# Will this change to a Trainium2 kernel pass its check?

The kernel runs 3 model parts in a row (fnetb, mingru, cerebras) on the 8 cores of one Trainium2 chip. It is written with Tile and Bass and kept as a source tree under src/, which a build step joins into one file. The check builds it, runs it in the instruction-level simulator with the race detector on, and compares the outputs with a reference. The source before the change passes.

## The change

~~~diff
--- a/src/cerebras/finish.py
+++ b/src/cerebras/finish.py
@@ -1,9 +1,6 @@
 from concourse import mybir
-from src.common import consts
 from src.common.tick import wait
 A = mybir.AluOpType
-def load(core):
-    consts.put(core, core.late, core.ACT, [("end_bias", consts.row(core, "cerebras_b_down"))])
 def finish(core):
     c, mem, out = core, core.mem, core.bank[4][:, 0:192]
     c.links.scatter(c.links.parts, mem["parts"][:], mem["partial"][:])
--- a/src/cerebras/prepare.py
+++ b/src/cerebras/prepare.py
@@ -1,7 +1,4 @@
-from src.common import consts
 from src.common.tick import wait
-def load(core):
-    consts.put(core, core.late, core.ACT, [("v_bias", consts.row(core, "cerebras_b_v")), ("o_bias", consts.row(core, "cerebras_b_o"))])
 def build(core):
     c, V, mem = core, core.DVE, core.mem
     V.memset(mem["ones32"][:], 1.0)
--- a/src/common/columns.py
+++ b/src/common/columns.py
@@ -12,11 +12,12 @@
             self.first[name] = self.n
             self.rows.append((self.n, source))
             self.n += source.shape[0] // 128
-    def load(self):
+    def loads(self):
+        return [lambda at=at, source=source: self.load(at, source) for at, source in self.rows]
+    def load(self, at, source):
         c, vecs = self.core, self.core.mem["vecs"]
-        for at, source in self.rows:
-            n = source.shape[0] // 128
-            c.small.by(c.ACT.dma_start(out=vecs[at : at + n, :], in_=source.rearrange("(r p) -> r p", p=128)), 16)
+        n = source.shape[0] // 128
+        c.small.by(c.SP.dma_start(out=vecs[at : at + n, :], in_=source.rearrange("(r p) -> r p", p=128)), 16)
         c.holds(c.small, vecs)
     def build(self):
         c, mem, n = self.core, self.core.mem, self.n
--- a/src/common/consts.py
+++ b/src/common/consts.py
@@ -18,8 +18,7 @@
     c.holds(c.dve, *c.names("ident32", "ident", "ones"))
 def row(core, name):
     return core.ins[name].rearrange("(o d) -> o d", o=1)
-def put(core, tick, eng, pairs):
-    for name, source in pairs:
-        tick.by(eng.dma_start(out=core.mem[name][:], in_=source), 16)
-        core.holds(tick, core.mem[name])
+def put(core, name, vector):
+    core.late.by(core.SP.dma_start(out=core.mem[name][:], in_=row(core, vector)), 16)
+    core.holds(core.late, core.mem[name])
 
--- a/src/common/stream.py
+++ b/src/common/stream.py
@@ -10,9 +10,10 @@
         self.core, self.landed = core, [Tick(core.tc, f"load{i}") for i in range(SEMS)]
         self.rows, self.loads, self.by_name, self.next, self.head, self.issued = [], [], {}, 0, 0, 0
         self.flying = []
+        self.depth = DEPTH
     def list(self, rows):
         for row in rows:
-            if len(row) != 4:
+            if callable(row) or len(row) != 4:
                 self.rows.append(row)
                 continue
             name, source, shape, units = row
@@ -27,10 +28,15 @@
         c = self.core
         for _ in range(min(most, len(self.rows) - self.next)):
             row = self.rows[self.next]
-            if isinstance(row, tuple) and len(row) == 1:
+            if callable(row):
+                row()
+            elif row == ("slow",):
+                self.depth = 1
+            elif isinstance(row, tuple) and len(row) == 1:
                 if row[0] not in c.marks:
                     return
                 wait(c.SP, *c.marks[row[0]])
+                self.depth = DEPTH
             elif isinstance(row, tuple):
                 if row[4] not in c.free:
                     return
@@ -43,8 +49,8 @@
                 return
             self.next += 1
     def hold(self):
-        if len(self.flying) >= DEPTH:
-            wait(self.core.SP, *self.flying[-DEPTH])
+        if len(self.flying) >= self.depth:
+            wait(self.core.SP, *self.flying[-self.depth])
     def ring_load(self, load):
         c, i = self.core, self.issued
         over = [x for x in self.loads[:i] if x.at < load.at + load.units - UNITS and x.at + x.units > load.at - UNITS]
--- a/src/fnetb/tables.py
+++ b/src/fnetb/tables.py
@@ -1,5 +1,5 @@
 from concourse import bass
-from src.common import consts, ring
+from src.common import ring
 from src.common.tick import wait
 def load(core):
     c, mem, ins = core, core.mem, core.ins
@@ -16,10 +16,6 @@
         c.holds(c.table[2 * i + 1], mem["x_cols"])
     c.table[4].by(c.SP.dma_start(out=mem["x_rows"][:], in_=ins["fnetb_x"][bass.ds(pid * 128, 128), :]), 16)
     c.holds(c.table[4], mem["x_rows"])
-def load_rows(core):
-    rows = (("gain_row", "fnetb_g_b0"), ("bias_row", "fnetb_b_b0"), ("down_bias", "fnetb_b_m0down"))
-    for name, source in rows:
-        consts.put(core, core.late, core.ACT, [(name, consts.row(core, source))])
 def spread_rows(core):
     c, mem = core, core.mem
     wait(c.PE, *c.late.now)
--- a/src/mingru/biases.py
+++ b/src/mingru/biases.py
@@ -1,10 +1,7 @@
 from concourse import mybir
-from src.common import consts
 from src.common.tick import wait
 from src.mingru.config import F_BIAS, OPEN
 A = mybir.AluOpType
-def load(core):
-    consts.put(core, core.late, core.ACT, [("out_bias", consts.row(core, "mingru_b_o"))])
 def build(core):
     c, out = core, core.mem["forget_bias"]
     cols = c.columns.span(F_BIAS, 0, 6)
--- a/src/plan.py
+++ b/src/plan.py
@@ -11,13 +11,20 @@
     core.columns.list(fnetb_config.COLUMNS + mingru_config.COLUMNS + cerebras_config.COLUMNS)
 def stream(core):
     ins, values = core.ins, core.mem["values"]
-    keys = lambda first, last: cerebras.keys(ins, first, last)
-    early, later = (lambda a, b: cerebras.values(ins, values, a, b, "values, first half")), (lambda a, b: cerebras.values(ins, values, a, b, "values, second half"))
-    up, down, sides, gated, heads = fnetb.up(ins), fnetb.down(ins), mingru.sides(ins), mingru.up(ins), cerebras.heads(ins)
-    rows = fnetb.tables(ins) + up[:4] + keys(0, 2) + [("pair0",)] + up[4:] + down[:3] + [("shared0",)]
-    rows += down[3:] + keys(2, 7) + [("pair1",)] + mingru.gates(ins) + sides[:3] + [("shared1",)]
-    rows += sides[3:] + keys(7, 10) + early(0, 6) + [("ends",)] + early(6, 8) + keys(10, 13) + gated[:2] + [("pair2",)]
-    rows += gated[2:] + mingru.down(ins) + [("shared2",)] + keys(13, 16) + heads[:6] + later(8, 10) + [("pair3",)]
-    rows += [("rows",)] + heads[6:] + later(10, 16) + cerebras.dense(ins)
+    slow, keys = [("slow",)], lambda first, last: cerebras.keys(ins, first, last)
+    early = lambda a, b: cerebras.values(ins, values, a, b, "values, first half")
+    later = lambda a, b: cerebras.values(ins, values, a, b, "values, second half")
+    vectors = (("gain_row", "fnetb_g_b0"), ("bias_row", "fnetb_b_b0"), ("down_bias", "fnetb_b_m0down"), ("out_bias", "mingru_b_o"))
+    vectors += (("v_bias", "cerebras_b_v"), ("o_bias", "cerebras_b_o"), ("end_bias", "cerebras_b_down"))
+    small = core.columns.loads() + [lambda v=v: consts.put(core, *v) for v in vectors]
+    tables, up, down, gates, sides = fnetb.tables(ins), fnetb.up(ins), fnetb.down(ins), mingru.gates(ins), mingru.sides(ins)
+    gated, gated_down, heads, dense = mingru.up(ins), mingru.down(ins), cerebras.heads(ins), cerebras.dense(ins)
+    rows = [*tables, *small[:3], *up[:1], *small[3:7], *up[1:2], *small[7:11], *up[2:3], *small[11:16], *up[3:4], *small[16:], *up[4:]]
+    rows += [*keys(0, 2), *slow, *down[:2], ("pair0",), *down[2:6], *slow, *keys(2, 3), ("shared0",)]
+    rows += [*keys(3, 7), *gates[:5], *early(0, 2), *gates[5:], *sides[:2], *slow, *sides[2:4], ("pair1",)]
+    rows += [*sides[4:], *keys(7, 10), *early(2, 6), *slow, *early(6, 8), ("shared1",)]
+    rows += [*keys(10, 13), *gated[:2], *slow, *keys(13, 15), ("ends",)]
+    rows += [*gated[2:], *gated_down, *slow, *keys(15, 16), ("pair2",), *heads[:4], *slow, *heads[4:6], ("shared2",)]
+    rows += [*heads[6:], *later(8, 16), *dense[:1], *slow, *dense[1:3], ("pair3",), *dense[3:5], *slow, *dense[5:7], ("rows",), *dense[7:]]
     core.stream.list(rows)
 
--- a/src/schedule.py
+++ b/src/schedule.py
@@ -32,10 +32,6 @@
 def fnet_layer(c):
     consts.load(c)
     tables.load(c)
-    c.columns.load()
-    tables.load_rows(c)
-    biases.load(c)
-    prepare.load(c)
     c.stream.pump()
     consts.build(c)
     c.rank = c.DVE.partition_id()
@@ -146,7 +142,6 @@
     preload.preload(c, F.Gelu_apprx_tanh)
     mix.exchange(c, mixed)
 def dense_part(c, gathers):
-    last.load(c)
     output.exchange(c, output.project(c))
     c.holds(c.pool, *gathers)
     c.stream.pump()
~~~

## Review

The diff moves the small vector loads from the ACT queue into rows of the SP stream, so the semaphores late and small, and the places that wait on them, decide much. Which lines of src/ set, increment or wait on late, small, the stream pump, the marks and the columns build?

~~~text
$ grep -rnE '\.late\b|\.small\b|late =|stream\.|\.marks|columns\.(load|build|span|list)|def holds|tables\.|biases\.|prepare\.|last\.' src
src/schedule.py:21:        c.marks[f"pair{e}"], c.marks[f"shared{e}"] = (c.links.pair[e], 16), (c.links.shared[e], 16)
src/schedule.py:22:    c.marks["ends"] = (c.links.ends, 16)
src/schedule.py:34:    tables.load(c)
src/schedule.py:35:    c.columns.load()
src/schedule.py:36:    tables.load_rows(c)
src/schedule.py:37:    biases.load(c)
src/schedule.py:38:    prepare.load(c)
src/schedule.py:39:    c.stream.pump()
src/schedule.py:54:    c.columns.build()
src/schedule.py:55:    biases.build(c)
src/schedule.py:59:    c.stream.pump()
src/schedule.py:63:    c.stream.pump()
src/schedule.py:73:    tables.spread_rows(c)
src/schedule.py:76:    c.stream.pump()
src/schedule.py:97:    c.stream.pump()
src/schedule.py:100:    c.stream.pump()
src/schedule.py:108:    c.stream.pump()
src/schedule.py:111:    c.stream.pump()
src/schedule.py:122:    c.marks["rows"] = (c.pool, v)
src/schedule.py:128:    prepare.build(c)
src/schedule.py:131:    c.stream.pump()
src/schedule.py:134:        c.stream.pump()
src/schedule.py:142:    c.stream.pump()
src/schedule.py:149:    last.load(c)
src/schedule.py:152:    c.stream.pump()
src/schedule.py:155:    last.finish(c)
src/common/core.py:12:        self.first, self.small, self.late = (Tick(tc, n) for n in ("first", "small", "late"))
src/common/core.py:20:        self.listed = [self.pe, self.act, self.dve, self.pool, self.first, self.small, self.late, *self.cached]
src/common/core.py:21:        self.listed += self.table + self.stream.landed
src/common/core.py:22:        self.together = [self.first, self.small, self.late, *self.table]
src/common/core.py:24:        self.marks = {}
src/common/core.py:30:    def holds(self, tick, *tensors):
src/common/stream.py:31:                if row[0] not in c.marks:
src/common/stream.py:33:                wait(c.SP, *c.marks[row[0]])
src/common/columns.py:19:            c.small.by(c.ACT.dma_start(out=vecs[at : at + n, :], in_=source.rearrange("(r p) -> r p", p=128)), 16)
src/common/columns.py:20:        c.holds(c.small, vecs)
src/common/columns.py:23:        wait(c.PE, *c.small.now)
src/fnetb/down.py:4:    w = [c.stream.use(f"fdown{k}") for k in range(6)]
src/fnetb/down.py:15:            wait(c.PE, *c.late.now)
src/fnetb/down.py:20:        c.stream.free(*(f"fdown{k}" for k in range(6)))
(78 lines in all)
~~~

The list was cut at 40 of 78 lines, but it showed stream.pump at src/schedule.py:39 before columns.build at line 54, and waits on small.now (columns.py:23) and late.now (down.py:15). Which marks exist before the first pump at line 39, and in what order do pumps, loads and builds run?

~~~text
$ cat -n src/schedule.py | sed -n '1,80p'
1	from concourse import mybir
2	from src import plan, stores
3	from src.cerebras import dense, finish as last, heads, intake, mix, out as output, prepare, scores, weights, widen
4	from src.cerebras.keys import BANKS, Keys
5	from src.common import consts, norm, preload, sums
6	from src.common.arena import BF
7	from src.common.core import Core
8	from src.common.flip import flip
9	from src.common.tick import wait, waits
10	from src.common.warm import warm
11	from src.fnetb import angles, columns, config as fnetb, down, finish, tables, tokens, up
12	from src.mingru import biases, carry, config as mingru, gates, out, sides, trail, up as gated
13	F = mybir.ActivationFunctionType
14	def run(tc, ins, outs):
15	    c = Core(tc, ins, outs)
16	    plan.place(c)
17	    plan.stream(c)
18	    c.turned, c.keys = [], Keys(c)
19	    gathers = [c.nc.dram_tensor(f"gather{i}", [1024, 768], BF) for i in (0, 1)]
20	    for e in range(4):
21	        c.marks[f"pair{e}"], c.marks[f"shared{e}"] = (c.links.pair[e], 16), (c.links.shared[e], 16)
22	    c.marks["ends"] = (c.links.ends, 16)
23	    with c.section("all layers"):
24	        fnet_layer(c)
25	        gates_part(c, gathers[0])
26	        gated_part(c)
27	        attention(c, hand_over(c), gathers[1])
28	        dense_part(c, gathers)
29	    for out, gathered in zip(outs, gathers):
30	        stores.store(c, out[:, :], gathered[:, :])
31	    stores.store(c, outs[2][:, :], c.mem["all_y"][:].rearrange("p r d -> p (r d)"))
32	def fnet_layer(c):
33	    consts.load(c)
34	    tables.load(c)
35	    c.columns.load()
36	    tables.load_rows(c)
37	    biases.load(c)
38	    prepare.load(c)
39	    c.stream.pump()
40	    consts.build(c)
41	    c.rank = c.DVE.partition_id()
42	    warm(c, 36)
43	    c.links.greet()
44	    preload.prepare(c)
45	    angles.turn(c, 0)
46	    angles.turn(c, 1)
47	    for k in range(8):
48	        if k + 2 < 8:
49	            angles.turn(c, k + 2)
50	        tokens.add(c, k)
51	    ready = tokens.evacuate(c)
52	    sums.send(c, 0, columns.product(c, 1, ready))
53	    columns.product(c, 0, ready)
54	    c.columns.build()
55	    biases.build(c)
56	    preload.preload(c, F.Gelu_apprx_tanh)
57	    c.keys.flip("aa")
58	    summed = sums.receive(c, 0)
59	    c.stream.pump()
60	    xt = c.mem["xt0"]
61	    ready = turn_over(c, 0, summed, fnetb.EPS, True, xt, fnetb.GAIN, fnetb.BIAS, flips="aaaa")
62	    hid = up.up(c, xt, ready)
63	    c.stream.pump()
64	    sums.send(c, 1, down.product(c, 1, xt, hid))
65	    down.product(c, 0, xt, hid)
66	def turn_over(c, e, ready, eps, centred, xt, gain, bias=None, keep=None, flips=""):
67	    pieces = norm.halves(c)
68	    v = norm.stats(c, pieces, eps, centred, ready, keep)
69	    c.keys.flip(flips)
70	    return sums.share(c, e, xt, flip(c, xt, norm.scale(c, pieces, centred, v), gain, bias))
71	def gates_part(c, gather):
72	    mem = c.mem
73	    tables.spread_rows(c)
74	    c.keys.flip("aaaa")
75	    summed = sums.receive(c, 1)
76	    c.stream.pump()
77	    v = norm.stats(c, norm.halves(c), fnetb.EPS, True, summed)
78	    kept = finish.rows(c, v)
79	    c.keys.flip("aaaaaaa")
80	    v = finish.mean_square(c, kept, mingru.EPS)
~~~

The marks pair0 to shared3 and ends are set at src/schedule.py:20-22, before the first pump at line 39, while "rows" comes only at line 122; columns.build is at 54. Given the diff's stream hunks, where does pump stop or return, what feeds flying, and what does a depth of 1 make hold wait for?

~~~text
$ cat -n src/common/stream.py | sed -n '1,80p'
1	from src.common.arena import REGION
2	from src.common.tick import Tick, wait, waits
3	UNIT, UNITS, SEMS, DEPTH = 1536, REGION["ring"][1] // 1536, 24, 6
4	class Load:
5	    def __init__(self, name, source, shape, units, at):
6	        self.name, self.source, self.shape, self.units, self.at = name, source, shape, units, at
7	        self.tensor, self.landed, self.ready, self.freed = None, None, 0, None
8	class Stream:
9	    def __init__(self, core):
10	        self.core, self.landed = core, [Tick(core.tc, f"load{i}") for i in range(SEMS)]
11	        self.rows, self.loads, self.by_name, self.next, self.head, self.issued = [], [], {}, 0, 0, 0
12	        self.flying = []
13	    def list(self, rows):
14	        for row in rows:
15	            if len(row) != 4:
16	                self.rows.append(row)
17	                continue
18	            name, source, shape, units = row
19	            if self.head % UNITS + units > UNITS:
20	                self.head += UNITS - self.head % UNITS
21	            load = Load(name, source, shape, units, self.head)
22	            self.head += units
23	            self.rows.append(load)
24	            self.loads.append(load)
25	            self.by_name[name] = load
26	    def pump(self, most=99):
27	        c = self.core
28	        for _ in range(min(most, len(self.rows) - self.next)):
29	            row = self.rows[self.next]
30	            if isinstance(row, tuple) and len(row) == 1:
31	                if row[0] not in c.marks:
32	                    return
33	                wait(c.SP, *c.marks[row[0]])
34	            elif isinstance(row, tuple):
35	                if row[4] not in c.free:
36	                    return
37	                self.hold()
38	                waits(c.SP, c.free[row[4]])
39	                tick = c.cached[len(self.flying) % len(c.cached)]
40	                self.flying.append((tick, tick.by(c.SP.dma_start(out=row[3], in_=row[1]), 16)))
41	                c.holds(tick, row[2])
42	            elif not self.ring_load(row):
43	                return
44	            self.next += 1
45	    def hold(self):
46	        if len(self.flying) >= DEPTH:
47	            wait(self.core.SP, *self.flying[-DEPTH])
48	    def ring_load(self, load):
49	        c, i = self.core, self.issued
50	        over = [x for x in self.loads[:i] if x.at < load.at + load.units - UNITS and x.at + x.units > load.at - UNITS]
51	        if i >= SEMS:
52	            over.append(self.loads[i - SEMS])
53	        if any(x.freed is None for x in over):
54	            return False
55	        self.hold()
56	        load.tensor = c.mem.place(load.name, "ring", load.at % UNITS * UNIT, load.shape)
57	        for x in over:
58	            wait(c.SP, c.pe, x.freed)
59	        load.landed = self.landed[i % SEMS]
60	        load.ready = load.landed.by(c.SP.dma_start(out=load.tensor[:], in_=load.source), 16)
61	        self.flying.append((load.landed, load.ready))
62	        c.holds(load.landed, load.tensor)
63	        self.issued += 1
64	        return True
65	    def use(self, name):
66	        load = self.by_name[name]
67	        assert load.tensor is not None, f"{name} has not been issued: its place is still taken"
68	        wait(self.core.PE, load.landed, load.ready)
69	        return load.tensor
70	    def free(self, *names):
71	        for name in names:
72	            load = self.by_name[name]
73	            load.freed = self.core.pe.n
74	            self.core.holds(self.core.pe, load.tensor)
~~~

Pump stops at an absent mark, at a row[4] missing from c.free, or at a ring place not yet freed (stream.py:31-43); depth 1 waits for the last flying load (47). The diff now loads end_bias, v_bias, o_bias, out_bias, gain_row, bias_row, down_bias and vecs in the first rows. Where are these tiles placed, written and read?

~~~text
$ grep -rnE 'end_bias|v_bias|o_bias|out_bias|gain_row|bias_row|down_bias|"vecs"|\.vecs|REGION' src
src/schedule.py:101:    product = lambda s: out.product(c, s, "go", 6, lambda f: (c.dve, counts[s, f]), "out_bias")
src/common/arena.py:3:REGION = {"const": (0, 7168), "keys": (7168, 49152), "values": (56320, 49152), "ring": (105472, 67584), "act": (173056, 39744)}
src/common/arena.py:12:        start, size = REGION[region]
src/common/stream.py:1:from src.common.arena import REGION
src/common/stream.py:3:UNIT, UNITS, SEMS, DEPTH = 1536, REGION["ring"][1] // 1536, 24, 6
src/common/columns.py:5:PLAN = {"cols": ("const", 1024, (128, 112), F32), "vecs": ("const", 1472, (112, 128), BF)}
src/common/columns.py:16:        c, vecs = self.core, self.core.mem["vecs"]
src/common/columns.py:24:        v = c.pe.by(c.PE.matmul(c.bank[7][:, 0:n], lhsT=mem["vecs"][0:n, :], rhs=mem["ident"][0:n, 0:n], start=True, stop=True))
src/common/columns.py:28:        c.holds(c.pe, mem["vecs"], mem["ident"], c.bank[7])
src/fnetb/down.py:16:            ins = mm(out, mem["ones"][:], mem["down_bias"][:, columns], start=False, stop=True)
src/fnetb/down.py:21:        c.holds(c.pe, xt, *c.names("ident", "ones", "down_bias"))
src/fnetb/tables.py:20:    rows = (("gain_row", "fnetb_g_b0"), ("bias_row", "fnetb_b_b0"), ("down_bias", "fnetb_b_m0down"))
src/fnetb/tables.py:33:    c.holds(c.pe, *c.names("ones", "gain_row", "bias_row"), *c.bank[4:8])
src/fnetb/tables.py:34:    c.holds(c.act, *c.names("gain_rows", "bias_rows"))
src/fnetb/plan.py:6:    "gain_rows": ("values", LATER + 6144, (128, 768), BF), "bias_rows": ("values", LATER + 7680, (128, 768), BF),
src/fnetb/plan.py:7:    "wide": ("values", LATER + 9216, (128, 768), F32), "gain_row": ("act", 23040, (1, 768), BF), "bias_row": ("act", 24576, (1, 768), BF),
src/fnetb/plan.py:8:    "down_bias": ("const", 2304, (1, 768), BF),
src/fnetb/finish.py:9:    wide, keep, gain, bias = c.names("wide", "keep", "gain_rows", "bias_rows")
src/mingru/biases.py:7:    consts.put(core, core.late, core.ACT, [("out_bias", consts.row(core, "mingru_b_o"))])
src/mingru/plan.py:10:    "forget_bias": ("const", 5376, (128, 12), F32), "out_bias": ("const", 3840, (1, 768), BF),
src/cerebras/plan.py:3:    "v_bias": ("const", 5440, (1, 384), BF), "o_bias": ("const", 6208, (1, 192), BF), "ones32": ("const", 6592, (128, 1), F32),
src/cerebras/plan.py:12:    "x_own": ("act", 28800, (128, 192), F32), "end_bias": ("act", 30368, (1, 192), BF),
src/cerebras/finish.py:6:    consts.put(core, core.late, core.ACT, [("end_bias", consts.row(core, "cerebras_b_down"))])
src/cerebras/finish.py:11:    c.PE.matmul(out, lhsT=mem["ones"][:], rhs=mem["end_bias"][:], start=True, stop=False)
src/cerebras/finish.py:19:    c.holds(c.pe, *c.names("parts", "ident", "ones", "end_bias"), c.bank[4])
src/cerebras/prepare.py:4:    consts.put(core, core.late, core.ACT, [("v_bias", consts.row(core, "cerebras_b_v")), ("o_bias", consts.row(core, "cerebras_b_o"))])
src/cerebras/heads.py:35:    c.PE.matmul(out, lhsT=mem["ones"][:, 0:64], rhs=mem["v_bias"][:], start=True, stop=False)
src/cerebras/heads.py:42:    c.holds(c.pe, *c.names("h_t", "ones", "v_bias"), c.bank[0])
src/cerebras/out.py:8:    c.PE.matmul(out, lhsT=mem["ones"][:], rhs=mem["o_bias"][:], start=False, stop=False)
src/cerebras/out.py:16:    c.holds(c.pe, *c.names("ident", "x_slice", "ones", "o_bias", "all_mix"), c.bank[0])
~~~

The placements appeared: end_bias is at act 30368 with 192 BF values, and only src/cerebras/finish.py:11 was printed as its reader, yet the change writes it among the first rows. Which other tiles are placed in the act region, and do any of them cover offsets 30368 to 30752?

~~~text
$ grep -rnE '"act",|\("act"|ACT_|"values", |"const", ' src
src/common/core.py:11:        self.pe, self.act, self.dve, self.pool = (Tick(tc, n) for n in ("pe", "act", "dve", "pool"))
src/common/shared.py:3:    "xt0": ("act", 0, (128, 2, 6, 128), BF), "xt1": ("act", 3072, (128, 2, 6, 128), BF), "hidden": ("act", 6144, (128, 12, 256), BF),
src/common/shared.py:4:    "send": ("act", 12288, (128, 768), BF), "rows": ("act", 13824, (128, 768), BF), "keep": ("act", 15360, (128, 768), BF),
src/common/shared.py:5:    **{f"recv{e}": ("act", 16896 + 1536 * e, (128, 768), BF) for e in range(4)},
src/common/shared.py:6:    "stat": ("act", 39424, (128, 8), F32), "raw": ("act", 39456, (128, 12), F32), "spare": ("act", 39520, (128, 8), F32),
src/common/shared.py:7:    "square_sums": ("act", 39552, (128, 2), F32),
src/common/consts.py:5:    "ident32": ("const", 0, (128, 128), F32), "ident": ("const", 512, (128, 128), BF), "ones": ("const", 1984, (1, 128), BF), "hello": ("const", 2240, (128, 16), BF),
src/common/columns.py:5:PLAN = {"cols": ("const", 1024, (128, 112), F32), "vecs": ("const", 1472, (112, 128), BF)}
src/fnetb/plan.py:4:    "cos_t": ("values", 0, (128, 2, 1024), BF), "sin_t": ("values", 4096, (128, 2, 1024), BF), "x_cols": ("values", 8192, (128, 8, 384), BF),
src/fnetb/plan.py:5:    "angles": ("values", 14336, (128, 8, 512), BF), "x_rows": ("values", LATER, (128, 768), BF), "mixed": ("values", LATER + 3072, (128, 3, 512), BF),
src/fnetb/plan.py:6:    "gain_rows": ("values", LATER + 6144, (128, 768), BF), "bias_rows": ("values", LATER + 7680, (128, 768), BF),
src/fnetb/plan.py:7:    "wide": ("values", LATER + 9216, (128, 768), F32), "gain_row": ("act", 23040, (1, 768), BF), "bias_row": ("act", 24576, (1, 768), BF),
src/fnetb/plan.py:8:    "down_bias": ("const", 2304, (1, 768), BF),
src/mingru/plan.py:4:    "state": ("values", LATER, (128, 6, 256), F32), "product": ("values", LATER + 6144, (128, 6, 256), F32),
src/mingru/plan.py:5:    "decay": ("values", LATER + 12288, (128, 2, 256), F32), "drop": ("values", LATER + 14336, (128, 2, 256), F32),
src/mingru/plan.py:6:    "feed": ("values", LATER + 16384, (128, 2, 256), F32), "side": ("values", LATER + 18432, (128, 6, 256), BF),
src/mingru/plan.py:7:    "trail": ("values", LATER + 21504, (128, 2, 256), BF), "last": ("values", LATER + 22528, (128, 2, 12), F32),
src/mingru/plan.py:8:    "step": ("values", LATER + 22624, (128, 12), F32), "carries": ("values", LATER + 23072, (128, 4, 12), F32),
src/mingru/plan.py:9:    "carry": ("values", LATER + 23264, (128, 2, 6), F32), "step_t": ("act", 35680, (12, 128), F32), "steps_t": ("act", 31584, (12, 8, 128), F32), "opened": ("act", 3072, (128, 2, 512), BF),
src/mingru/plan.py:10:    "forget_bias": ("const", 5376, (128, 12), F32), "out_bias": ("const", 3840, (1, 768), BF),
src/cerebras/mix.py:19:    c.holds(c.pe, *c.names("new_v", "spread", "values", "weights_t"), out)
src/cerebras/plan.py:3:    "v_bias": ("const", 5440, (1, 384), BF), "o_bias": ("const", 6208, (1, 192), BF), "ones32": ("const", 6592, (128, 1), F32),
src/cerebras/plan.py:4:    "parity": ("const", 6624, (128, 192), BF),
src/cerebras/plan.py:5:    "flipped_keys": ("keys", 0, (128, 192, 128), BF), "values": ("values", 0, (128, 96, 256), BF),
src/cerebras/plan.py:6:    "row_in": ("act", 16896, (64, 768), BF), "rows_in": ("act", 23040, (64, 768), BF), "stat_in": ("act", 39584, (64, 8), F32),
src/cerebras/plan.py:7:    "raw_in": ("act", 39616, (64, 12), F32), "all_mix": ("act", 25728, (128, 8, 192), BF), "parts": ("act", 25728, (128, 8, 192), BF),
src/cerebras/plan.py:8:    "all_x": ("act", 6144, (128, 8, 102), F32), "x_sent": ("act", 29600, (128, 102), F32), "h_t": ("act", 3072, (128, 12, 64), BF), "q_t": ("act", 4608, (128, 192), BF),
src/cerebras/plan.py:9:    "k_t": ("act", 4992, (128, 192), BF), "qk": ("act", 5376, (128, 192), F32), "new_v": ("act", 24576, (64, 384), BF),
src/cerebras/plan.py:10:    "spread": ("act", 25344, (64, 3, 64), BF), "scores": ("act", 0, (128, 192), F32), "weights": ("act", 768, (64, 384), F32),
src/cerebras/plan.py:11:    "twice": ("act", 23040, (64, 3, 2, 128), BF), "weights_t": ("act", 37728, (128, 2, 192), BF), "mix_t": ("act", 38496, (128, 192), BF),
src/cerebras/plan.py:12:    "x_own": ("act", 28800, (128, 192), F32), "end_bias": ("act", 30368, (1, 192), BF),
src/cerebras/plan.py:13:    "x_slice": ("act", 30752, (128, 192), BF), "peak": ("act", 31136, (64, 16), F32), "y_own": ("act", 31200, (128, 192), BF),
src/cerebras/plan.py:14:    "wide_rows": ("act", 31584, (128, 1536), BF), "h2_t": ("act", 0, (128, 12, 128), BF), "hidden3": ("act", 3072, (128, 6, 128), BF),
src/cerebras/plan.py:15:    "partial": ("act", 34656, (128, 1536), BF), "all_y": ("act", 0, (128, 8, 192), BF),
~~~

By the printed offsets end_bias spans 30368 to 30752 (192 values of 2 bytes); x_sent ends at 30008 (29600 plus 102 times 4) and x_slice starts at 30752, so no printed act tile overlaps it. The earlier semaphore grep printed small and late in core.together at src/common/core.py:22; what do together, holds and the sections do with these ticks?

~~~text
$ cat -n src/common/core.py | sed -n '1,70p'
1	from src.common.arena import Arena
2	from src.common.columns import Columns
3	from src.common.exchange import Links
4	from src.common.stream import Stream
5	from src.common.tick import Tick
6	class Core:
7	    def __init__(self, tc, ins, outs):
8	        self.tc, self.nc, self.ins, self.outs = tc, tc.nc, ins, outs
9	        nc = tc.nc
10	        self.PE, self.ACT, self.DVE, self.POOL, self.SP = nc.tensor, nc.scalar, nc.vector, nc.gpsimd, nc.sync
11	        self.pe, self.act, self.dve, self.pool = (Tick(tc, n) for n in ("pe", "act", "dve", "pool"))
12	        self.first, self.small, self.late = (Tick(tc, n) for n in ("first", "small", "late"))
13	        self.cached = [Tick(tc, f"cached{i}") for i in range(6)]
14	        self.table = [Tick(tc, f"table{i}") for i in range(5)]
15	        self.mem = Arena(nc)
16	        self.bank = self.mem.banks
17	        self.columns = Columns(self)
18	        self.stream = Stream(self)
19	        self.links = Links(self)
20	        self.listed = [self.pe, self.act, self.dve, self.pool, self.first, self.small, self.late, *self.cached]
21	        self.listed += self.table + self.stream.landed
22	        self.together = [self.first, self.small, self.late, *self.table]
23	        self.free = {}
24	        self.marks = {}
25	        self.evacuated = [[] for _ in range(8)]
26	        self.kept = 0
27	        self.held = {}
28	    def section(self, name):
29	        return Section(self, name)
30	    def holds(self, tick, *tensors):
31	        assert tick.n > tick.base, tick.name
32	        self.held.update({(id(t), tick.name): (tick, tick.n, t) for t in tensors})
33	    def names(self, *names):
34	        return [self.mem[n] for n in names]
35	class Section:
36	    def __init__(self, core, name):
37	        self.core, self.name = core, name
38	    def __enter__(self):
39	        c = self.core
40	        for t in c.listed:
41	            t.base, t.seen = t.n, {}
42	        self.done, c.held = {}, {}
43	        self.ctx = c.tc.tile_critical(name=self.name, done=self.done)
44	        return self.ctx.__enter__()
45	    def __exit__(self, *error):
46	        c = self.core
47	        for tick, n, t in c.held.values():
48	            n = tick.n if tick in c.together else n
49	            self.done.setdefault((tick.sem, n - tick.base), []).append(t[:])
50	        for t in c.listed:
51	            if t.n > t.base:
52	                self.done.setdefault((t.sem, t.n - t.base), [])
53	        return self.ctx.__exit__(*error)
~~~

The lines showed small and late in together, held to the full count, while cached0 to cached5 are six separate ticks outside it. stream.py:39 reuses tick len(flying) modulo 6, guarded by flying[-6]; depth 1 waits on flying[-1] alone. Which lines of src/ define the plan's row lists, their counts and the free entries?

~~~text
$ grep -rnE 'def (keys|values|heads|dense|tables|up|down|gates|sides)\(|\.free\[|\bfor [a-z, ]+ in range\(.*\)\]|return \[|cached|\.landed|flying|\.free = |COLUMNS = |arrived' src
src/schedule.py:126:def attention(c, arrived, gather):
src/schedule.py:135:    ready = intake.flip(c, intake.normalize(c, arrived))
src/schedule.py:140:    scored = scores.cached(c, c.keys, q)
src/schedule.py:145:    mixed = mix.cached(c, weights.columns(c, d, a))
src/common/sums.py:44:    return [ready, [c.links.shared[e].now]]
src/common/flip.py:30:    return [c.dve.now, c.act.now]
src/common/norm.py:7:    return [core.bank[h][:, 0:384] for h in (0, 1)]
src/common/arena.py:9:        self.banks = [nc.alloc_psum_tensor(f"bank{i}", [128, 512], F32) for i in range(8)]
src/common/core.py:13:        self.cached = [Tick(tc, f"cached{i}") for i in range(6)]
src/common/core.py:14:        self.table = [Tick(tc, f"table{i}") for i in range(5)]
src/common/core.py:20:        self.listed = [self.pe, self.act, self.dve, self.pool, self.first, self.small, self.late, *self.cached]
src/common/core.py:21:        self.listed += self.table + self.stream.landed
src/common/core.py:23:        self.free = {}
src/common/core.py:34:        return [self.mem[n] for n in names]
src/common/stream.py:7:        self.tensor, self.landed, self.ready, self.freed = None, None, 0, None
src/common/stream.py:10:        self.core, self.landed = core, [Tick(core.tc, f"load{i}") for i in range(SEMS)]
src/common/stream.py:12:        self.flying = []
src/common/stream.py:38:                waits(c.SP, c.free[row[4]])
src/common/stream.py:39:                tick = c.cached[len(self.flying) % len(c.cached)]
src/common/stream.py:40:                self.flying.append((tick, tick.by(c.SP.dma_start(out=row[3], in_=row[1]), 16)))
src/common/stream.py:46:        if len(self.flying) >= DEPTH:
src/common/stream.py:47:            wait(self.core.SP, *self.flying[-DEPTH])
src/common/stream.py:59:        load.landed = self.landed[i % SEMS]
src/common/stream.py:60:        load.ready = load.landed.by(c.SP.dma_start(out=load.tensor[:], in_=load.source), 16)
src/common/stream.py:61:        self.flying.append((load.landed, load.ready))
src/common/stream.py:62:        c.holds(load.landed, load.tensor)
src/common/stream.py:68:        wait(self.core.PE, load.landed, load.ready)
src/common/exchange.py:15:        self.pair, self.shared = ([tick(f"{n}{e}") for e in range(4)] for n in ("pair", "shared"))
src/common/exchange.py:19:        self.root = [tick(f"root{i}") for i in range(3)]
src/common/exchange.py:21:    def to_pair(self, arrived, read, theirs, mine):
src/common/exchange.py:24:            c.POOL.remote_dma(theirs, mine, arrived.sem, read.sem, **route(arm, arm.logical % 8 ^ 1))
src/common/exchange.py:25:        arrived.arrives(16)
src/common/exchange.py:28:    def gather(self, arrived, theirs, mine):
src/common/exchange.py:29:        self.broadcast(arrived, theirs, mine, repeat="R p f -> S p R f")
src/common/exchange.py:30:    def scatter(self, arrived, theirs, mine):
src/common/exchange.py:31:        self.broadcast(arrived, theirs, mine, rearrange="R p (S f) -> S p R f")
src/common/exchange.py:32:    def broadcast(self, arrived, theirs, mine, **pattern):
src/common/exchange.py:34:        G.remote_dma_broadcast_einops(theirs, mine, arrived.sem, self.cast.sem, **pattern)
src/common/exchange.py:36:        arrived.arrives(16)
src/common/exchange.py:51:    def transfer(self, arm, rank, arrived, theirs, mine):
(98 lines in all)
~~~

The list was cut at 40 of 98 lines and showed no row-list definition in src/cerebras, but it confirmed that flying is filled only at stream.py:40 and 61 among the printed lines. src/cerebras/plan.py was printed with the tile placements; does it also define keys, values, heads and dense, and how many five-part rows does each keys or values slice give?

~~~text
$ cat -n src/cerebras/plan.py | sed -n '14,70p'
14	    "wide_rows": ("act", 31584, (128, 1536), BF), "h2_t": ("act", 0, (128, 12, 128), BF), "hidden3": ("act", 3072, (128, 6, 128), BF),
15	    "partial": ("act", 34656, (128, 1536), BF), "all_y": ("act", 0, (128, 8, 192), BF),
16	}
17	def two_by_two(source):
18	    return source.rearrange("b h s e -> (b h s e)").rearrange("(q p x) -> p q x", p=128, x=256)
19	def keys(ins, first, last):
20	    source = two_by_two(ins["cerebras_k_past"])
21	    return [(f"key{i}", source[:, 6 * i : 6 * i + 6, :], (128, 6, 256), 2) for i in range(first, last)]
22	def values(ins, tensor, first, last, key):
23	    source = two_by_two(ins["cerebras_v_past"])
24	    return [(f"value{i}", source[:, 6 * i : 6 * i + 6, :], tensor, tensor[:, 6 * i : 6 * i + 6, :], key) for i in range(first, last)]
25	def heads(ins):
26	    fours = lambda name: ins[name].rearrange("(k c p) d -> k p c d", p=128, c=4)
27	    return [(f"c{n}{k}", fours(f"cerebras_w_{n}")[k], (128, 4, 384), 2) for n in "qkv" for k in range(3)]
28	def dense(ins):
29	    up = ins["cerebras_w_up"].rearrange("(k c p) d -> k p c d", p=128, c=2)
30	    down = ins["cerebras_w_down"].rearrange("(k p) d -> k p d", p=128)
31	    rows = [("co", ins["cerebras_w_o"].rearrange("(c p) d -> p c d", p=128), (128, 12, 192), 3)]
32	    return rows + [(f"cu{k}", up[k], (128, 2, 768), 2) for k in range(6)] + [(f"cd{k}", down[k], (128, 1536), 2) for k in range(6)]
~~~

Keys, heads and dense give four-part ring loads and values the five-part rows, so value0 to value15 take cached ticks; sides or keys rows loaded at depth 1 may skip a wait on a value. Which row lists do fnetb and mingru give, and which lines wait on the cached ticks or set c.free?

~~~text
$ grep -rnE 'c(ore)?\.cached|c(ore)?\.free\[|, [0-9]\) for |, [0-9]\)\]|mem\["values"\]|c\.stream\.(use|pump)' src
src/schedule.py:19:    gathers = [c.nc.dram_tensor(f"gather{i}", [1024, 768], BF) for i in (0, 1)]
src/schedule.py:39:    c.stream.pump()
src/schedule.py:59:    c.stream.pump()
src/schedule.py:63:    c.stream.pump()
src/schedule.py:76:    c.stream.pump()
src/schedule.py:81:    pieces = [mem["keep"][:, 384 * h : 384 * h + 384] for h in (0, 1)]
src/schedule.py:97:    c.stream.pump()
src/schedule.py:100:    c.stream.pump()
src/schedule.py:108:    c.stream.pump()
src/schedule.py:111:    c.stream.pump()
src/schedule.py:131:    c.stream.pump()
src/schedule.py:134:        c.stream.pump()
src/schedule.py:142:    c.stream.pump()
src/schedule.py:152:    c.stream.pump()
src/common/norm.py:7:    return [core.bank[h][:, 0:384] for h in (0, 1)]
src/common/stream.py:38:                waits(c.SP, c.free[row[4]])
src/common/stream.py:39:                tick = c.cached[len(self.flying) % len(c.cached)]
src/fnetb/down.py:4:    w = [c.stream.use(f"fdown{k}") for k in range(6)]
src/fnetb/tokens.py:29:    c.free["values, first half"] = [c.pe.now]
src/fnetb/plan.py:11:    return [(f"{t}_d", ins[f"fnetb_{t}_d"].rearrange("(c p) d -> p c d", p=128), (128, 3, 768), 3) for t in ("cos", "sin")]
src/fnetb/plan.py:14:    return [(f"fup{k}", w[128 * k : 128 * k + 128, :], (128, 1536), 2) for k in range(6)]
src/fnetb/plan.py:17:    return [(f"fdown{k}", w[k], (128, 2, 768), 2) for k in range(6)]
src/fnetb/columns.py:5:    w = [c.stream.use("cos_d"), c.stream.use("sin_d")]
src/fnetb/up.py:8:    fours = [range(f, f + 4) for f in range(0, SPLIT, 4)]
src/fnetb/up.py:14:    w = [c.stream.use(f"fup{k}") for k in range(6)]
src/plan.py:13:    ins, values = core.ins, core.mem["values"]
src/mingru/gates.py:13:        c.stream.use(f"gf{k}")
src/mingru/gates.py:14:        c.stream.use(f"gu{k}")
src/mingru/trail.py:17:    c.free["values, second half"] = [c.dve.now]
src/mingru/sides.py:10:        c.stream.use(f"gy{k}")
src/mingru/plan.py:16:    return [(f"g{n}{k}", w[n][k], (128, 2, 768), 2) for k in range(3) for n in "fu"]
src/mingru/plan.py:18:    return [(f"g{n}{k}", pairs(ins, f"mingru_w_{n}")[k], (128, 2, 768), 2) for n in "yo" for k in range(3)]
src/mingru/plan.py:21:    return [(f"{n}{k}", w[n][k], (128, 3, 1024), 4) for k in range(2) for n in ("mg", "mu")]
src/mingru/plan.py:23:    return [(f"md{k}", pairs(ins, "mingru_w_mdown")[k], (128, 2, 768), 2) for k in range(4)]
src/mingru/up.py:19:    w = {n: [c.stream.use(f"{n}{k}") for k in range(2)] for n in ("mg", "mu")}
src/mingru/up.py:20:    steps = [(p, OWN) for p in (0, 1)] + [(p, BOTH) for p in (2, 3)] + [(p, OTHER) for p in (0, 1)]
src/mingru/out.py:4:    w = [c.stream.use(f"{name}{k}") for k in range(chunks // 2)]
src/mingru/carry.py:55:    entering = out[:].rearrange("p g c -> p (g c)")[:, bass.ds(c.rank * 6, 6)]
src/cerebras/mix.py:12:    waits(c.PE, [t.now for t in c.cached])
src/cerebras/mix.py:15:            lhsT, rhs = mem["values"][:, q, 128 * s : 128 * s + 128], mem["weights_t"][:, s, 2 * q : 2 * q + 2]
(50 lines in all)
~~~

PE in src/cerebras/mix.py:12 waits on every cached total; no fnetb or mingru row list is five-part; values, second half is freed by dve.now alone at trail.py:17, and the change moves value10 to value15 before pair3. Which lines read the tiles placed from LATER, and do plan.py and the files that drop the consts import still resolve it?

~~~text
$ grep -rnE '\bconsts\b|"(trail|carries|carry|last|step|state|product|decay|drop|feed|side)"|late\.now' src
src/schedule.py:5:from src.common import consts, norm, preload, sums
src/schedule.py:33:    consts.load(c)
src/schedule.py:40:    consts.build(c)
src/fnetb/down.py:15:            wait(c.PE, *c.late.now)
src/fnetb/tables.py:2:from src.common import consts, ring
src/fnetb/tables.py:22:        consts.put(core, core.late, core.ACT, [(name, consts.row(core, source))])
src/fnetb/tables.py:25:    wait(c.PE, *c.late.now)
src/plan.py:3:from src.common import columns, consts, shared
src/plan.py:9:    for table in (consts.PLAN, columns.PLAN, shared.PLAN, fnetb.TENSORS, mingru.TENSORS, cerebras.TENSORS):
src/mingru/gates.py:24:        bias, decay, drop, feed = mem["forget_bias"], mem["decay"][:, r, :], mem["drop"][:, r, :], mem["feed"][:, r, :]
src/mingru/gates.py:34:    c.holds(c.act, *c.names("decay", "drop", "forget_bias"), *c.bank[5:8])
src/mingru/gates.py:35:    c.holds(c.dve, *c.names("decay", "drop", "feed", "cols"))
src/mingru/trail.py:12:            t = mem["trail"][:, f % 2, at]
src/mingru/trail.py:13:            v = c.dve.by(V.scalar_tensor_tensor(t, mem["product"][:, f, at], mem["carry"][:, s, f : f + 1], mem["state"][:, f, at], op0=A.mult, op1=A.add))
src/mingru/trail.py:15:            counts[s, f] = c.dve.by(V.tensor_tensor(mem["hidden"][:, f, at], t, mem["side"][:, f, at], op=A.mult))
src/mingru/trail.py:16:    c.holds(c.dve, *c.names("trail", "product", "state", "carry", "side", "hidden"))
src/mingru/sides.py:16:    c, side = core, core.mem["side"]
src/mingru/biases.py:2:from src.common import consts
src/mingru/biases.py:7:    consts.put(core, core.late, core.ACT, [("out_bias", consts.row(core, "mingru_b_o"))])
src/mingru/plan.py:4:    "state": ("values", LATER, (128, 6, 256), F32), "product": ("values", LATER + 6144, (128, 6, 256), F32),
src/mingru/plan.py:5:    "decay": ("values", LATER + 12288, (128, 2, 256), F32), "drop": ("values", LATER + 14336, (128, 2, 256), F32),
src/mingru/plan.py:6:    "feed": ("values", LATER + 16384, (128, 2, 256), F32), "side": ("values", LATER + 18432, (128, 6, 256), BF),
src/mingru/plan.py:7:    "trail": ("values", LATER + 21504, (128, 2, 256), BF), "last": ("values", LATER + 22528, (128, 2, 12), F32),
src/mingru/plan.py:8:    "step": ("values", LATER + 22624, (128, 12), F32), "carries": ("values", LATER + 23072, (128, 4, 12), F32),
src/mingru/plan.py:9:    "carry": ("values", LATER + 23264, (128, 2, 6), F32), "step_t": ("act", 35680, (12, 128), F32), "steps_t": ("act", 31584, (12, 8, 128), F32), "opened": ("act", 3072, (128, 2, 512), BF),
src/mingru/scan.py:8:        V.tensor_tensor_scan(mem["product"][:, f, at], decay[:, at], decay[:, at], 1.0, op0=A.mult, op1=A.bypass)
src/mingru/scan.py:11:        ins = V.tensor_tensor_scan(mem["state"][:, f, at], decay[:, at], feed[:, at], 0.0, op0=A.mult, op1=A.add)
src/mingru/scan.py:17:    V.tensor_copy(mem["last"][:, :, 0:6], at_end("product"))
src/mingru/scan.py:18:    v = c.dve.by(V.tensor_copy(mem["last"][:, :, 6:12], at_end("state")))
src/mingru/scan.py:19:    c.holds(c.dve, *c.names("product", "state", "last"))
src/mingru/out.py:11:            terms.append((mem["ones"][:], lambda h: mem[bias][:, 384 * h : 384 * h + 384], c.late.now))
src/mingru/carry.py:10:    c, V, step = core, core.DVE, core.mem["step"]
src/mingru/carry.py:11:    first, second = in_order(c, c.mem["last"], 12)
src/mingru/carry.py:17:    c.holds(c.dve, step, c.mem["last"])
src/mingru/carry.py:23:    w = c.pe.by(c.PE.transpose(bank[0:12, 0:128], mem["step"][:], mem["ident32"][:]))
src/mingru/carry.py:29:    c.holds(c.pe, *c.names("step", "ident32"), bank)
src/mingru/carry.py:41:    c, V, out = core, core.DVE, core.mem["carries"]
src/mingru/carry.py:56:    first, second = in_order(c, c.mem["carry"], 6)
src/mingru/carry.py:57:    ends, _ = in_order(c, c.mem["last"], 12)
src/mingru/carry.py:62:    c.holds(c.dve, out, *c.names("carry", "last"))
(46 lines in all)
~~~

src/plan.py:3 imports consts, and the printed uses in tables.py and biases.py lie in removed lines; down.py:15 waits on late.now, set in full if the first pump reaches all small rows. LATER tiles appear in DVE, PE and ACT lines. Ring offset 106 puts md3 over go0, so is there a pump between go's free and the use of md3?

~~~text
$ cat -n src/schedule.py | sed -n '81,156p'
81	    pieces = [mem["keep"][:, 384 * h : 384 * h + 384] for h in (0, 1)]
82	    wait(c.ACT, c.dve, kept[1])
83	    c.keys.flip("aaaa")
84	    scaled = norm.scale(c, pieces, False, v)
85	    ready = sums.share(c, 1, mem["xt1"], flip(c, mem["xt1"], scaled, mingru.GAIN))
86	    c.links.to_root(0, lambda r: gather[128 * r : 128 * r + 128, :], mem["keep"][:])
87	    c.holds(c.pool, mem["keep"])
88	    c.holds(c.dve, mem["keep"])
89	    c.holds(c.act, mem["keep"])
90	    preload.preload(c, F.Sigmoid)
91	    waits(c.PE, ready[0])
92	    begun = sides.begin(c, mem["xt1"])
93	    waits(c.PE, ready[1])
94	    joined = carry.join(c, gates.forget_and_feed(c, mem["xt1"], lambda f: None))
95	    sided = sides.end(c, mem["xt1"], begun)
96	    carry.exchange(c, joined)
97	    c.stream.pump()
98	    c.keys.flip("aaaaaaaa")
99	    counts = trail.trail(c, carry.combine(c, carry.receive(c)), sided)
100	    c.stream.pump()
101	    product = lambda s: out.product(c, s, "go", 6, lambda f: (c.dve, counts[s, f]), "out_bias")
102	    sums.send(c, 2, product(1))
103	    product(0)
104	def gated_part(c):
105	    mem = c.mem
106	    c.keys.flip("aaaaaa")
107	    summed = sums.receive(c, 2)
108	    c.stream.pump()
109	    ready = turn_over(c, 2, summed, mingru.EPS, False, mem["xt0"], mingru.MLP_GAIN, keep=mem["keep"], flips="aaaa")
110	    counts = gated.up(c, mem["xt0"], ready)
111	    c.stream.pump()
112	    product = lambda s: out.product(c, s, "md", 8, lambda f: (c.dve, counts[f // 2, s]))
113	    sums.send(c, 3, product(1))
114	    product(0)
115	def hand_over(c):
116	    summed = sums.receive(c, 3)
117	    a, d = sums.copy(c, 0, c.mem["keep"], [n for _, n in summed])
118	    wait(c.POOL, c.act, a)
119	    wait(c.POOL, c.dve, d)
120	    keep = c.mem["keep"]
121	    v = c.links.fan_out(c.links.rows, c.mem["row_in"][:], lambda r: keep[64 * (r % 2) : 64 * (r % 2) + 64, :])
122	    c.marks["rows"] = (c.pool, v)
123	    c.sliced = c.links.fan_out(c.links.slices, c.mem["x_slice"][:], lambda r: keep[:, 192 * (r % 4) : 192 * (r % 4) + 192])
124	    c.holds(c.pool, *c.names("keep", "row_in", "x_slice"))
125	    return v
126	def attention(c, arrived, gather):
127	    mem = c.mem
128	    prepare.build(c)
129	    c.links.to_root(1, lambda r: gather[128 * r : 128 * r + 128, :], mem["keep"][:])
130	    c.holds(c.pool, mem["keep"])
131	    c.stream.pump()
132	    while c.keys.n < BANKS:
133	        c.keys.flip("ad"[c.keys.n % 2])
134	        c.stream.pump()
135	    ready = intake.flip(c, intake.normalize(c, arrived))
136	    q, k = heads.query_and_key(c, ready)
137	    v = heads.value(c)
138	    preload.preload(c, F.Exp)
139	    multiplied = scores.multiply(c, q, k)
140	    scored = scores.cached(c, c.keys, q)
141	    new = scores.new(c, multiplied)
142	    c.stream.pump()
143	    d, a, spread = weights.rows(c, scored, new)
144	    mix.new(c, spread, v)
145	    mixed = mix.cached(c, weights.columns(c, d, a))
146	    preload.preload(c, F.Gelu_apprx_tanh)
147	    mix.exchange(c, mixed)
148	def dense_part(c, gathers):
149	    last.load(c)
150	    output.exchange(c, output.project(c))
151	    c.holds(c.pool, *gathers)
152	    c.stream.pump()
153	    warm(c, 60)
154	    dense.down(c, dense.up(c, widen.flip(c, widen.normalize(c))))
155	    last.finish(c)
~~~

Yes: go is used at lines 102-103, pump runs at 108, md is used at 113-114; flips before line 96 sum to 2+4+4+7+4=21, all loaded before ends. Left: value0 (flying 26) shares cached2 with value2 (38), and index 32, at depth 1, waits on 31. Does the documentation allow two outstanding DMA increments under a wait on the total?

~~~text
$ grep -rnE '[Ss]emaphore.*(race|order|increment|ambig|wait)|increments?.*(race|order|ambig|meet|outstanding)|race detector' docs
(library or docs, not printed)
~~~

The page docs/trainium-docs/engines/05-dma-engines.md says that, while two DMAs on one semaphore are in flight, a wait for the count of the first can be met before the first has fully landed. By stream.py:39-47 cached2 is first waited on at flying 44, for the total of value0 and value2, so that hazard closes. Open: tokens.py and the columns count were not read.

## Verdict

1. The change moves vector loads from ACT to SP, lengthens the stream and adds depth-1 stretches. 2. Counts: 2+6+2+6+1+4=21 loads fill ring units 0 to 44 before gates stop the pump at schedule.py:39, so all small rows likely precede columns.build (54) and the late waits (down.py:15, tables.py:25). The number of column rows was not printed. 3. Memory: end_bias, act 30368 to 30752, meets no printed act tile (x_sent ends at 30008, x_slice starts at 30752). 4. Marks: loads needed before each exchange still precede its mark: 21 flips before ends need key0 to key6. md3 waits for go0, freed at 103, and a pump runs at 108 before md's use at 113. Heads stop at key11 until the pump at 111. No cycle was found. 5. The heaviest risk is cached ticks: depth 1 leaves value0 (26) unwaited when value2 (38) reuses cached2, and value7 (43) when value8 (67) reuses cached1. The next waits, at 44 and 73, ask for both increments, and mix.py:12 waits for the totals, so no wait has a second way to be met. 6. Values: stream.py:38 still waits for the free counts; trail.py:12-17 puts the last DVE reads before the second-half count. Readers in the unread lines remain open and weigh little. It likely passes.

Forecast: passes.

## The check

~~~text
tile_stack_fnetb_mingru_cerebras.py: 53 modules, 1645 lines
Relative error of output 0 in the simulator: 3.646e-03
Relative error of output 1 in the simulator: 6.318e-03
Relative error of output 2 in the simulator: 7.431e-03
1 passed
~~~

## What the pass rests on

The check confirmed a pass: output errors are 3.646e-03, 6.318e-03 and 7.431e-03. The change's safety likely rests most on the small rows standing in the stream before the marks, since SP executes them in order. What does PE wait for in columns.build, and is the wait unconditional and for the whole small count?

~~~text
$ cat -n src/common/columns.py | sed -n '1,40p'
1	from concourse import mybir
2	from src.common.arena import BF, F32
3	from src.common.tick import wait
4	A = mybir.AluOpType
5	PLAN = {"cols": ("const", 1024, (128, 112), F32), "vecs": ("const", 1472, (112, 128), BF)}
6	class Columns:
7	    def __init__(self, core):
8	        self.core, self.rows, self.first, self.n = core, [], {}, 0
9	    def list(self, names):
10	        for name in names:
11	            source = self.core.ins[name]
12	            self.first[name] = self.n
13	            self.rows.append((self.n, source))
14	            self.n += source.shape[0] // 128
15	    def loads(self):
16	        return [lambda at=at, source=source: self.load(at, source) for at, source in self.rows]
17	    def load(self, at, source):
18	        c, vecs = self.core, self.core.mem["vecs"]
19	        n = source.shape[0] // 128
20	        c.small.by(c.SP.dma_start(out=vecs[at : at + n, :], in_=source.rearrange("(r p) -> r p", p=128)), 16)
21	        c.holds(c.small, vecs)
22	    def build(self):
23	        c, mem, n = self.core, self.core.mem, self.n
24	        wait(c.PE, *c.small.now)
25	        v = c.pe.by(c.PE.matmul(c.bank[7][:, 0:n], lhsT=mem["vecs"][0:n, :], rhs=mem["ident"][0:n, 0:n], start=True, stop=True))
26	        wait(c.DVE, c.pe, v)
27	        c.dve.by(c.DVE.tensor_copy(mem["cols"][:, 0:n], c.bank[7][:, 0:n]))
28	        c.evacuated[7] = [c.dve.now]
29	        c.holds(c.pe, mem["vecs"], mem["ident"], c.bank[7])
30	        c.holds(c.dve, mem["cols"], c.bank[7])
31	    def col(self, name, i):
32	        j = self.first[name] + i
33	        return self.core.mem["cols"][:, j : j + 1]
34	    def span(self, name, i, n):
35	        j = self.first[name] + i
36	        return self.core.mem["cols"][:, j : j + n]
~~~

Line 23 of columns.py was printed as the PE wait on small.now, and src/schedule.py:54 puts it ahead of turn_over at line 61. The mark shared0 comes from sums.share, called at schedule.py:70. What must PE have done before share lets its signal go, and on which engine is it sent?

~~~text
$ cat -n src/common/sums.py | sed -n '1,50p'
1	from src.common.tick import wait
2	def product(core, s, terms):
3	    c, counts = core, []
4	    for h in (0, 1):
5	        for i, (lhsT, rhs, ready) in enumerate(terms):
6	            if ready:
7	                wait(c.PE, *ready)
8	            ins = c.PE.matmul(c.bank[2 * s + h][:, 0:384], lhsT=lhsT, rhs=rhs(h), start=i == 0, stop=i == len(terms) - 1)
9	        counts.append(c.pe.by(ins))
10	    c.holds(c.pe, c.bank[2 * s], c.bank[2 * s + 1])
11	    return counts
12	def copy(core, s, out, counts):
13	    c = core
14	    wait(c.ACT, c.pe, counts[0])
15	    a = c.act.by(c.ACT.copy(out[:, 0:384], c.bank[2 * s][:, 0:384]))
16	    wait(c.DVE, c.pe, counts[1])
17	    d = c.dve.by(c.DVE.tensor_copy(out[:, 384:768], c.bank[2 * s + 1][:, 0:384]))
18	    c.holds(c.act, out, c.bank[2 * s])
19	    c.holds(c.dve, out, c.bank[2 * s + 1])
20	    return a, d
21	def send(core, e, counts):
22	    c, out, into = core, core.mem["send"], core.mem[f"recv{e}"]
23	    for eng in (c.ACT, c.DVE):
24	        wait(eng, *c.links.sent.now)
25	    a, d = copy(c, 1, out, counts)
26	    wait(c.POOL, c.act, a)
27	    wait(c.POOL, c.dve, d)
28	    c.links.to_pair(c.links.pair[e], c.links.sent, into[:], out[:])
29	    c.holds(c.pool, into, out)
30	def receive(core, e):
31	    c, counts, came = core, [], core.mem[f"recv{e}"]
32	    wait(c.PE, *c.links.pair[e].now)
33	    for h in (0, 1):
34	        ins = c.PE.matmul(c.bank[h][:, 0:384], lhsT=c.mem["ident"][:], rhs=came[:, 384 * h : 384 * h + 384], start=False, stop=True, skip_group_check=True)
35	        counts.append((c.pe, c.pe.by(ins)))
36	    c.holds(c.pe, came, c.mem["ident"], c.bank[0], c.bank[1])
37	    return counts
38	def share(core, e, xt, ready):
39	    c = core
40	    for tick, n in ready:
41	        wait(c.POOL, tick, n)
42	    c.links.to_pair(c.links.shared[e], c.links.lent, xt[:, 1], xt[:, 0])
43	    c.holds(c.pool, xt)
44	    return [ready, [c.links.shared[e].now]]
~~~

The list of rows in src/plan.py decides what stands ahead of each mark on SP. Which exact lines of the changed plan place the small rows and the mark shared0?

~~~text
$ cat -n src/plan.py | sed -n '1,32p'
1	from src.cerebras import config as cerebras_config
2	from src.cerebras import plan as cerebras
3	from src.common import columns, consts, shared
4	from src.fnetb import config as fnetb_config
5	from src.fnetb import plan as fnetb
6	from src.mingru import config as mingru_config
7	from src.mingru import plan as mingru
8	def place(core):
9	    for table in (consts.PLAN, columns.PLAN, shared.PLAN, fnetb.TENSORS, mingru.TENSORS, cerebras.TENSORS):
10	        core.mem.plan(table)
11	    core.columns.list(fnetb_config.COLUMNS + mingru_config.COLUMNS + cerebras_config.COLUMNS)
12	def stream(core):
13	    ins, values = core.ins, core.mem["values"]
14	    slow, keys = [("slow",)], lambda first, last: cerebras.keys(ins, first, last)
15	    early = lambda a, b: cerebras.values(ins, values, a, b, "values, first half")
16	    later = lambda a, b: cerebras.values(ins, values, a, b, "values, second half")
17	    vectors = (("gain_row", "fnetb_g_b0"), ("bias_row", "fnetb_b_b0"), ("down_bias", "fnetb_b_m0down"), ("out_bias", "mingru_b_o"))
18	    vectors += (("v_bias", "cerebras_b_v"), ("o_bias", "cerebras_b_o"), ("end_bias", "cerebras_b_down"))
19	    small = core.columns.loads() + [lambda v=v: consts.put(core, *v) for v in vectors]
20	    tables, up, down, gates, sides = fnetb.tables(ins), fnetb.up(ins), fnetb.down(ins), mingru.gates(ins), mingru.sides(ins)
21	    gated, gated_down, heads, dense = mingru.up(ins), mingru.down(ins), cerebras.heads(ins), cerebras.dense(ins)
22	    rows = [*tables, *small[:3], *up[:1], *small[3:7], *up[1:2], *small[7:11], *up[2:3], *small[11:16], *up[3:4], *small[16:], *up[4:]]
23	    rows += [*keys(0, 2), *slow, *down[:2], ("pair0",), *down[2:6], *slow, *keys(2, 3), ("shared0",)]
24	    rows += [*keys(3, 7), *gates[:5], *early(0, 2), *gates[5:], *sides[:2], *slow, *sides[2:4], ("pair1",)]
25	    rows += [*sides[4:], *keys(7, 10), *early(2, 6), *slow, *early(6, 8), ("shared1",)]
26	    rows += [*keys(10, 13), *gated[:2], *slow, *keys(13, 15), ("ends",)]
27	    rows += [*gated[2:], *gated_down, *slow, *keys(15, 16), ("pair2",), *heads[:4], *slow, *heads[4:6], ("shared2",)]
28	    rows += [*heads[6:], *later(8, 16), *dense[:1], *slow, *dense[1:3], ("pair3",), *dense[3:5], *slow, *dense[5:7], ("rows",), *dense[7:]]
29	    core.stream.list(rows)
~~~

PE waits at columns.py:24 for the whole small count, unconditionally; sums.py:38-43 sends shared0 from POOL only behind the ready counts of turn_over, emitted after columns.build; src/plan.py:22-24 places small[:3] before pair0 and shared0. If these three rows stand behind shared0 instead, do the eight cores block one another?

The order that matters is that the small rows stand in the SP stream ahead of ("shared0",) in src/plan.py:22-23. SP executes the mark as a wait (stream.py:33). With small[:3] moved behind shared0, the first pump still issues them in the program, so columns.py:24 still makes PE wait for the full small count. PE, in order, then likely never reaches the flip of turn_over (schedule.py:61), POOL never sends shared0 (sums.py:41-42), and each SP waits for a partner stuck in the same place.

~~~diff
--- a/src/plan.py
+++ b/src/plan.py
@@ -19,9 +19,9 @@
     small = core.columns.loads() + [lambda v=v: consts.put(core, *v) for v in vectors]
     tables, up, down, gates, sides = fnetb.tables(ins), fnetb.up(ins), fnetb.down(ins), mingru.gates(ins), mingru.sides(ins)
     gated, gated_down, heads, dense = mingru.up(ins), mingru.down(ins), cerebras.heads(ins), cerebras.dense(ins)
-    rows = [*tables, *small[:3], *up[:1], *small[3:7], *up[1:2], *small[7:11], *up[2:3], *small[11:16], *up[3:4], *small[16:], *up[4:]]
+    rows = [*tables, *up[:1], *small[3:7], *up[1:2], *small[7:11], *up[2:3], *small[11:16], *up[3:4], *small[16:], *up[4:]]
     rows += [*keys(0, 2), *slow, *down[:2], ("pair0",), *down[2:6], *slow, *keys(2, 3), ("shared0",)]
-    rows += [*keys(3, 7), *gates[:5], *early(0, 2), *gates[5:], *sides[:2], *slow, *sides[2:4], ("pair1",)]
+    rows += [*small[:3], *keys(3, 7), *gates[:5], *early(0, 2), *gates[5:], *sides[:2], *slow, *sides[2:4], ("pair1",)]
     rows += [*sides[4:], *keys(7, 10), *early(2, 6), *slow, *early(6, 8), ("shared1",)]
     rows += [*keys(10, 13), *gated[:2], *slow, *keys(13, 15), ("ends",)]
     rows += [*gated[2:], *gated_down, *slow, *keys(15, 16), ("pair2",), *heads[:4], *slow, *heads[4:6], ("shared2",)]
~~~

The kernel should build, then the simulated run likely deadlocks: SP should wait for the shared0 semaphore and PE for the small semaphore in columns.build, likely on all eight cores.

~~~text
tile_stack_fnetb_mingru_cerebras.py: 53 modules, 1645 lines
E   concourse.bass_interp.DeadlockException: Deadlock detected!
Core 1 deadlocked waiting for Sem101 (pe), sem=15 is_ge 16 in I-1226
Core 1 deadlocked waiting for Sem101 (pe), sem=15 is_ge 17 in I-1237
Core 1 deadlocked waiting for Sem106 (small), sem=176 is_ge 224 in I-1224
Core 1 deadlocked waiting for Sem103 (dve), sem=9 is_ge 23 in I-1327
Core 1 deadlocked waiting for Sem151 (shared0), sem=0 is_ge 16 in I-259
(cores stuck: [0, 1, 2, 3, 4, 5, 6, 7]; every core's waits and its program are in check.log)
1 failed
~~~

## Why

In the changed kernel the small rows of src/plan.py:22 stand in the SP stream ahead of the marks pair0 and shared0. PE waits in columns.build (columns.py:24) for the full small count before the turn_over call, and POOL sends shared0 in sums.share behind the counts that turn_over hands it. The check passed with this order. With small[:3] moved behind shared0 the run deadlocked: core 1 showed small at 176 of 224, short by 48, which is three loads of 16, and shared0 at 0 of 16; all eight cores were stuck. The runs do not isolate the cached ticks, the earlier load of end_bias or the other marks.

In these runs, the kernel held when no load counted in PE's wait on small stood behind SP's wait on shared0, and deadlocked when three of them did.

Read before the verdict: src/schedule.py:1-80, src/common/stream.py:1-80, src/common/core.py:1-70, src/cerebras/plan.py:14-70, src/schedule.py:81-156.
